# Will this change to a Trainium2 kernel pass its check?

The kernel runs 3 model parts in a row (pe, gru, lumina) on the 8 cores of one Trainium2 chip. It is written with Tile and Bass and kept as a source tree under src/, which a build step joins into one file. The check builds it, runs it in the instruction-level simulator with the race detector on, and compares the outputs with a reference. The source before the change passes.

## The change

~~~diff
--- a/src/pe/attention.py
+++ b/src/pe/attention.py
@@ -4,7 +4,7 @@
 PIECES = ((0, 512), (512, 768))
 BANKS_MAX, BANKS_SCORE, BANKS_OUT, BANKS_EARLY = banks.of("max")[::2], banks.of("score"), banks.of("out"), banks.of("tile")
 JOBS = [(j, h) for j in range(len(CHUNKS)) for h in range(2)]
-LEAD = 1
+SPARE = 9
 EARLY = 2
 LATER = (1, 3)
 class State:
@@ -12,11 +12,14 @@
         self.max_ring, self.score_ring = softmax.Pass(BANKS_MAX), softmax.Pass(BANKS_SCORE)
         self.early_ring = softmax.Pass(BANKS_EARLY)
         self.rows, self.scored, self.weighed, self.inverse, self.divided = {}, {}, {}, {}, {}
-        self.first, self.maxes = [], []
+        self.first, self.maxes, row = [], [], None
         for i, job in enumerate(JOBS):
             first, second, finish = max_units(k, self, job, self.early_ring if i < EARLY else self.max_ring)
-            (self.first if i < EARLY else self.maxes).extend(first)
-            self.maxes += [*second, finish]
+            self.first += first if i < EARLY else []
+            units = second if i < EARLY else first + second
+            self.maxes += [units[0], *([row] if row else []), *units[1:]]
+            row = finish
+        self.maxes.append(row)
     def early(self, k, count):
         for _ in range(count):
             self.first.pop(0)()
@@ -25,14 +28,15 @@
     j, h = job
     _, _, t0, n, _, _ = CHUNKS[j]
     tiles = n // P
+    m, marks = sb.pe_m1[:, h, 0:tiles], []
     def unit(t, i):
         k0, width = PIECES[i]
         softmax.max_unit(k, (ring, s.max_ring)[i], sb.pe_qa[:, h, t0 + t * P : t0 + (t + 1) * P], sb.pe_ka[:, h], k0, width, sb.pe_m2[:, h, t, i : i + 1])
+        if (t, i) == (tiles - 1, 1):
+            k.dve.after(*s.max_ring.read[s.max_ring.count - 1])
+            marks.append(k.dve.mark(nc.vector.reduce_max(out=m, in_=sb.pe_m2[:, h, 0:tiles], axis=AXIS.X)))
     def finish():
-        m = sb.pe_m1[:, h, 0:tiles]
-        k.dve.after(*s.max_ring.read[s.max_ring.count - 1])
-        mark = k.dve.mark(nc.vector.reduce_max(out=m, in_=sb.pe_m2[:, h, 0:tiles], axis=AXIS.X))
-        s.rows[job] = softmax.max_rows(k, m, mark, tiles, s.max_ring, sb.pe_qa[64:65, h, t0 : t0 + n], k.dve)
+        s.rows[job] = softmax.max_rows(k, m, marks[0], tiles, s.max_ring, sb.pe_qa[64:65, h, t0 : t0 + n], k.dve)
     return [lambda t=t: unit(t, 0) for t in range(tiles)], [lambda t=t: unit(t, 1) for t in range(tiles)], finish
 def units_of(job):
     tiles = 512 // CHUNKS[job[0]][3]
@@ -92,16 +96,17 @@
     for call in p.beside:
         maxes.pop(0)()
         call()
-    for _ in range(LEAD):
-        maxes.pop(0)()
+    beside = len(maxes)
     for i in range(len(units) + 2 + LATER[-1]):
         if i < len(units):
             score(k, s, *units[i])
-        if maxes:
+        if i in p.late:
+            p.late[i]()
+        while maxes and len(maxes) > beside - (i + 1) * beside / (len(units) - SPARE):
             maxes.pop(0)()
         if 2 <= i < len(units) + 2:
             job, t, tiles = units[i - 2]
-            k.pe.after(k.dve, p.values[min((t + tiles - 1) // 4, 2)])
+            k.pe.after(k.dve, p.values[2])
             value(k, s, job, t, tiles)
             if t + tiles == TILES:
                 later[i + LATER[0]] = lambda job=job: invert(k, s, job)
--- a/src/pe/first.py
+++ b/src/pe/first.py
@@ -125,16 +125,19 @@
     s.early(k, 1)
     f.value_product(1, 0, 1)
     s.early(k, 2)
+    f.value_product(1, 2, 3)
+    f.values(1)
     p = f.p
     k.norms, p.tables = f.n, f.tables[2]
-    def last():
-        k.pe.after(k.act, k.act.n)
-        f.angled(2, 0)
-        f.summed(2, 0, bank=project.BANK_SPARE)
-        f.values(1)
+    def value_product():
         f.value_product(2, 0, 1)
         p.last = f.marks[2]
-        f.values(2)
-    p.beside = (lambda: None, lambda: f.value_product(1, 2, 3), lambda: None, lambda: None, last)
+    def queries():
+        f.angled(2, 0)
+        k.pe.after(k.pool, k.cols)
+        f.summed(2, 0, bank=project.BANK_SPARE)
+    none = lambda: None
+    p.beside = (none, none, none, value_product, none, lambda: f.values(2))
+    p.late = {0: queries}
     return p, s
 
--- a/src/pe/layer.py
+++ b/src/pe/layer.py
@@ -34,6 +34,7 @@
     silu = mod.condition(k, (k.pool, k.cols))
     attention.run(k, projected, s)
     k.sp.after(k.pe, projected.last)
+    k.sp.after(k.pe, projected.turns[2, 0].turned)
     k.sp.after(k.dve, projected.turns[2, 0].raw)
     load.own_rows(k, loads.own)
     for key, out, in_ in (*load.down_weights(k)[4:], *lumina_load.mod_weights(k)[:1]):
~~~

## Review

The change reorders max units, drops LEAD, moves the queries of turn 2 to a late step and swaps a wait on k.act for one on k.pool. What does src/pe/attention.py look like before the change, and which waits stand there?

~~~text
$ cat -n src/pe/attention.py | sed -n '1,80p'
1	from src.common import banks, softmax, tables
2	from src.common.names import AXIS, P
3	from src.pe.config import CHUNKS, SCALE, TILES
4	PIECES = ((0, 512), (512, 768))
5	BANKS_MAX, BANKS_SCORE, BANKS_OUT, BANKS_EARLY = banks.of("max")[::2], banks.of("score"), banks.of("out"), banks.of("tile")
6	JOBS = [(j, h) for j in range(len(CHUNKS)) for h in range(2)]
7	LEAD = 1
8	EARLY = 2
9	LATER = (1, 3)
10	class State:
11	    def __init__(self, k):
12	        self.max_ring, self.score_ring = softmax.Pass(BANKS_MAX), softmax.Pass(BANKS_SCORE)
13	        self.early_ring = softmax.Pass(BANKS_EARLY)
14	        self.rows, self.scored, self.weighed, self.inverse, self.divided = {}, {}, {}, {}, {}
15	        self.first, self.maxes = [], []
16	        for i, job in enumerate(JOBS):
17	            first, second, finish = max_units(k, self, job, self.early_ring if i < EARLY else self.max_ring)
18	            (self.first if i < EARLY else self.maxes).extend(first)
19	            self.maxes += [*second, finish]
20	    def early(self, k, count):
21	        for _ in range(count):
22	            self.first.pop(0)()
23	def max_units(k, s, job, ring):
24	    sb, nc = k.sb, k.nc
25	    j, h = job
26	    _, _, t0, n, _, _ = CHUNKS[j]
27	    tiles = n // P
28	    def unit(t, i):
29	        k0, width = PIECES[i]
30	        softmax.max_unit(k, (ring, s.max_ring)[i], sb.pe_qa[:, h, t0 + t * P : t0 + (t + 1) * P], sb.pe_ka[:, h], k0, width, sb.pe_m2[:, h, t, i : i + 1])
31	    def finish():
32	        m = sb.pe_m1[:, h, 0:tiles]
33	        k.dve.after(*s.max_ring.read[s.max_ring.count - 1])
34	        mark = k.dve.mark(nc.vector.reduce_max(out=m, in_=sb.pe_m2[:, h, 0:tiles], axis=AXIS.X))
35	        s.rows[job] = softmax.max_rows(k, m, mark, tiles, s.max_ring, sb.pe_qa[64:65, h, t0 : t0 + n], k.dve)
36	    return [lambda t=t: unit(t, 0) for t in range(tiles)], [lambda t=t: unit(t, 1) for t in range(tiles)], finish
37	def units_of(job):
38	    tiles = 512 // CHUNKS[job[0]][3]
39	    return [(job, t, tiles) for t in range(0, TILES, tiles)]
40	def score(k, s, job, t, tiles):
41	    sb, (j, h) = k.sb, job
42	    _, _, t0, n, _, _ = CHUNKS[j]
43	    probs = (sb.pe_PT0, sb.pe_PT1)[h]
44	    if t == 0:
45	        k.pe.after(k.dve, s.rows[job])
46	    free = (k.pe, s.weighed.get((j - 1, h, t + tiles - 1)))
47	    keys = [sb.pe_ka[:, h, u * P : (u + 1) * P] for u in range(t, t + tiles)]
48	    s.scored[job, t] = softmax.score_unit(k, s.score_ring, sb.pe_qa[:, h, t0 : t0 + n], keys, n, SCALE, probs[:, t : t + tiles, 0:n], free)
49	def value(k, s, job, t, tiles):
50	    sb, (j, h) = k.sb, job
51	    n = CHUNKS[j][3]
52	    probs = (sb.pe_PT0, sb.pe_PT1)[h]
53	    if t == 0:
54	        k.pe.after(k.dve, s.divided.get((j - 1, h)))
55	    for u in range(t, t + tiles):
56	        s.weighed[j, h, u] = softmax.value_unit(k, sb.bank(BANKS_OUT[h])[:, 0:n], sb.pe_va[:, u, h * P : h * P + P], probs[:, u, 0:n], s.scored[job, t], u == 0, u == TILES - 1)
57	def invert(k, s, job):
58	    sb, (j, h) = k.sb, job
59	    n = CHUNKS[j][3]
60	    mine, sums = softmax.halves(h == 1)
61	    k.act.after(k.pe, s.weighed[j, h, TILES - 1])
62	    k.act.after(k.dve, s.divided.get((j - 1, h)))
63	    k.act.chain(softmax.log(k, sb.pe_ln[mine, 0:n], sb.bank(BANKS_OUT[h])[sums, 0:n]))
64	    s.inverse[job] = k.act.mark(softmax.inverse(k, sb.pe_rl[mine, 0:n], sb.pe_ln[mine, 0:n]))
65	def divide(k, s, job):
66	    sb, (j, h) = k.sb, job
67	    _, _, _, n, each, own = CHUNKS[j]
68	    mine = softmax.halves(h == 1)[0]
69	    src = sb.bank(BANKS_OUT[h])[mine, 0:n].rearrange("p (c w) -> p c w", w=each)
70	    rec = sb.pe_rl[mine, 0:n].rearrange("p (c w) -> p c w", w=each)
71	    k.dve.after(k.act, s.inverse[job])
72	    s.divided[job] = k.dve.mark(k.nc.vector.tensor_mul(sb.pe_mix[mine, :, own : own + each], src, rec))
73	    if h == 1:
74	        k.pool.after(k.dve, s.divided[job])
75	        k.x.scatter(f"mix{j}", sb.pe_mixall[:, :, own : own + each], sb.pe_mix[:, :, own : own + each])
76	def begin(k, p, n):
77	    for which in range(2):
78	        p.turns[0, which].hold(k.pe)
79	    k.pe.after(k.pool, p.blank)
80	    k.pe.after(k.act, n.copied[TILES - 1])
~~~

Those lines showed that each finish waits for the last max read, and that score waits on s.rows only at t == 0. They did not show the end of the file. What do begin and run do with p.beside, p.values and the later steps after line 80?

~~~text
$ cat -n src/pe/attention.py | sed -n '76,140p'
76	def begin(k, p, n):
77	    for which in range(2):
78	        p.turns[0, which].hold(k.pe)
79	    k.pe.after(k.pool, p.blank)
80	    k.pe.after(k.act, n.copied[TILES - 1])
81	    return State(k)
82	def run(k, p, s):
83	    for i in (1, 2):
84	        p.turns[i, 1].hold(k.pe)
85	    for which in range(2):
86	        k.pe.after(k.act, p.raw[2, which])
87	    k.pe.after(*s.early_ring.read[s.early_ring.count - 1])
88	    tables.use(k, tables.ATTENTION)
89	    maxes = s.maxes
90	    units = [unit for job in JOBS for unit in units_of(job)]
91	    later = {}
92	    for call in p.beside:
93	        maxes.pop(0)()
94	        call()
95	    for _ in range(LEAD):
96	        maxes.pop(0)()
97	    for i in range(len(units) + 2 + LATER[-1]):
98	        if i < len(units):
99	            score(k, s, *units[i])
100	        if maxes:
101	            maxes.pop(0)()
102	        if 2 <= i < len(units) + 2:
103	            job, t, tiles = units[i - 2]
104	            k.pe.after(k.dve, p.values[min((t + tiles - 1) // 4, 2)])
105	            value(k, s, job, t, tiles)
106	            if t + tiles == TILES:
107	                later[i + LATER[0]] = lambda job=job: invert(k, s, job)
108	                later[i + LATER[1]] = lambda job=job: divide(k, s, job)
109	        if i in later:
110	            later[i]()
111	    return s
~~~

The first lines of src/pe/attention.py showed max_units, score and value with their waits. What does src/pe/first.py define for value_product, angled, summed and values?

~~~text
$ cat -n src/pe/first.py | sed -n '1,80p'
1	from src.common import banks, rope
2	from src.common.warm import warm
3	from src.pe import attention, norm, project
4	from src.pe.config import CHUNKS, TILES, by_block
5	IDLE = {0: 10, 1: 3, 2: 3, 3: 3}
6	def blank(k, i):
7	    sb, j, h = k.sb, i // 2 % 2, i % 2
8	    cols = slice(640 * j, 640 * j + 640)
9	    part, value = ((sb.pe_qa[64:128, h, cols], 0.0), (sb.pe_ka[64:128, h, cols], 1.0), (sb.pe_va[:, 5 * h : 5 * h + 5, 64:192], 1.0))[i // 4]
10	    k.pool.after(k.pool, k.pool.n)
11	    return k.pool.chain(k.nc.gpsimd.memset(part, value))
12	class First:
13	    def __init__(self, k, loads):
14	        self.k, self.loads, self.n, self.p = k, loads, norm.Norm(), project.Chunks()
15	        self.angles, self.fold, self.marks, self.tables = rope.Tables(k.sb.pe_angx, project.BANK_SPARE), project.Fold(), {}, {}
16	    def stats(self, *tiles):
17	        for t in tiles:
18	            norm.stats(self.k, self.n, t, self.loads.x[t])
19	            norm.rows(self.k, self.n, t)
20	            if t <= 5:
21	                self.blank(t + 2)
22	    def blank(self, *parts):
23	        for i in parts:
24	            self.p.blank = blank(self.k, i)
25	    def scale(self, t):
26	        norm.scale(self.k, self.n, t)
27	    def turn(self, t):
28	        norm.turn(self.k, self.n, t, banks.of("tile"), project.BANK_SPARE, IDLE.get(t, 0))
29	    def bias(self):
30	        project.fold_bias(self.k, self.fold, self.loads.qkv, self.loads.early)
31	    def gain(self):
32	        project.fold_gain(self.k, self.fold, self.loads.early)
33	    def ready(self, i):
34	        self.k.pe.after(self.k.act, self.fold.bias)
35	        self.k.pe.after(self.k.act, self.n.copied[min(4 * i + 3, TILES - 1)])
36	        self.k.pe.after(self.k.dve, self.fold.scaled)
37	    def product(self, i, which):
38	        project.product(self.k, self.p, i, CHUNKS[i], which)
39	    def value_product(self, i, *tiles):
40	        self.marks[i] = project.value_product(self.k, self.p, i, CHUNKS[i], tiles)
41	    def values(self, i):
42	        project.values(self.k, self.p, i, CHUNKS[i], self.marks[i], self.fold.bias)
43	    def spread(self, i, *parts):
44	        sb, c = self.k.sb, CHUNKS[i]
45	        self.loads.angles.done(self.k.pool)
46	        jobs = [(sb.pe_angn[:, a, c[0] : c[0] + c[1]], by_block(out, c)) for a, out in enumerate((sb.pe_cosT, sb.pe_sinT))]
47	        self.make = self.angles.spread(self.k, jobs, parts)
48	    def table(self, i):
49	        self.tables[i] = self.make()
50	    def angled(self, i, which):
51	        project.angled(self.k, self.p, i, CHUNKS[i], self.tables[i], which)
52	    def summed(self, i, which, line=None, bank=None):
53	        project.summed(self.k, self.p, i, CHUNKS[i], which, line or self.k.act, bank)
54	def run(k, loads):
55	    f = First(k, loads)
56	    loads.consts.done(k.pe)
57	    f.blank(0, 1)
58	    f.stats(0, 1)
59	    f.scale(0)
60	    f.turn(0)
61	    f.stats(2)
62	    f.scale(1)
63	    f.turn(1)
64	    f.stats(3)
65	    f.bias()
66	    f.scale(2)
67	    f.turn(2)
68	    f.stats(4)
69	    f.scale(3)
70	    f.gain()
71	    f.turn(3)
72	    f.scale(4)
73	    f.stats(5)
74	    f.spread(0, 0, 1)
75	    f.stats(6)
76	    f.spread(0, 2, 3)
77	    warm(k, project.BANK_SPARE, 3)
78	    f.ready(0)
79	    f.product(0, 1)
80	    f.turn(4)
~~~

The first 80 lines of src/pe/first.py showed that product, value_product, values, angled and summed forward to project. What do angled, summed, value_product and values in src/pe/project.py write, in which banks, and what does each wait for?

~~~text
$ cat -n src/pe/project.py | sed -n '1,80p'
1	from src.common import banks, rope
2	from src.common.names import ACT, ALU, P
3	from src.pe.config import KC
4	BANK_Q, BANK_K, BANKS_TURN, BANK_V, BANK_SPARE = (banks.of(n) for n in ("q", "k", "pair", "v", "spare"))
5	class Fold:
6	    scaled = bias = 0
7	def fold_bias(k, f, weights, early):
8	    nc, sb = k.nc, k.sb
9	    weights.done(k.pe)
10	    early.done(k.pe)
11	    ps, pv = sb.bank(BANK_Q), sb.bank(BANK_K)[:, 0:P]
12	    for i in range(2):
13	        for c in range(KC):
14	            nc.tensor.matmul(ps[:, i : i + 1], lhsT=sb.w_qkv[:, i, c], rhs=sb.v_ba[:, c : c + 1], start=(c == 0), stop=False)
15	        inst = nc.tensor.matmul(ps[:, i : i + 1], lhsT=sb.v_bqkv[:, i], rhs=sb.k_ones[0:1, 0:1], start=False, stop=True)
16	    qk = k.pe.mark(inst)
17	    for c in range(KC):
18	        nc.tensor.matmul(pv, lhsT=sb.v_ba[:, c : c + 1].broadcast_to([P, P]), rhs=sb.w_qkv[:, 2, c], start=(c == 0), stop=False)
19	    f.qk, f.v = qk, k.pe.mark(nc.tensor.matmul(pv, lhsT=sb.k_ones[0:1, :], rhs=sb.v_bqkv[:, 2], start=False, stop=True))
20	    k.act.after(k.pe, f.v)
21	    f.bias = k.act.mark(nc.scalar.copy(sb.pe_cvb[:, :], pv))
22	def fold_gain(k, f, early):
23	    nc, sb, ps = k.nc, k.sb, k.sb.bank(BANK_Q)
24	    early.done(k.dve)
25	    gains = k.dve.mark(nc.vector.tensor_copy(sb.v_gaf[:, :], sb.v_ga[:, :]))
26	    k.dve.after(k.pe, f.qk)
27	    nc.vector.tensor_copy(sb.v_cqk[:, :], ps[:, 0:2])
28	    k.dve.after(k.pe, f.v)
29	    k.dve.after(k.dve, gains)
30	    for c in range(KC):
31	        inst = nc.vector.tensor_scalar_mul(sb.w_qkv[:, :, c], sb.w_qkv[:, :, c], sb.v_gaf[:, c : c + 1])
32	    f.scaled = k.dve.mark(inst)
33	class Chunks:
34	    def __init__(self):
35	        self.raw, self.angled, self.turns, self.values = {}, {}, {}, {}
36	def product(k, s, i, chunk, which):
37	    nc, sb = k.nc, k.sb
38	    _, _, t0, n, _, _ = chunk
39	    ps = sb.bank((BANK_Q, BANK_K)[which])[:, 0:n]
40	    k.pe.after(k.act, s.raw.get((i - 1, which)))
41	    for c in range(KC):
42	        inst = nc.tensor.matmul(ps, lhsT=sb.w_qkv[:, which, c], rhs=sb.pe_hT[:, c, t0 : t0 + n], start=(c == 0), stop=(c == KC - 1))
43	    k.act.after(k.pe, k.pe.mark(inst))
44	    k.act.after(k.dve, s.angled.get((i - 2, which)))
45	    s.raw[i, which] = k.act.mark(nc.scalar.activation(out=sb.pe_qb[:, i % 2, which, 0:n], in_=ps, func=ACT.Identity, bias=sb.v_cqk[:, which : which + 1], scale=1.0))
46	def value_product(k, s, i, chunk, tiles):
47	    nc, sb = k.nc, k.sb
48	    _, _, t0, n, _, _ = chunk
49	    ps = sb.bank(BANK_V)[:, 0:n]
50	    k.pe.after(k.dve, s.values.get(i - 1))
51	    for t in tiles:
52	        for c in range(KC):
53	            at = t0 + t * P
54	            inst = nc.tensor.matmul(ps[:, t * P : (t + 1) * P], lhsT=sb.pe_hT[:, c, at : at + P], rhs=sb.w_qkv[:, 2, c], start=(c == 0), stop=(c == KC - 1))
55	    return k.pe.mark(inst)
56	def angled(k, s, i, chunk, tables, which):
57	    sb = k.sb
58	    _, _, t0, n, _, _ = chunk
59	    cols, before = slice(t0, t0 + n), s.turns.get((i - 1, which))
60	    k.dve.after(k.act, tables)
61	    s.angled[i, which] = rope.products(
62	        k, sb.pe_qb[:, i % 2, which, 0:n], (k.act, s.raw[i, which]), sb.pe_cosT[:, cols], sb.pe_sinT[:, cols],
63	        sb.pe_t1[:, which, 0:n], sb.pe_t2[:, which, 0:n], before.turned if before else None,
64	    )
65	def summed(k, s, i, chunk, which, line, bank=None):
66	    sb = k.sb
67	    _, _, t0, n, _, _ = chunk
68	    cols, dst, before = slice(t0, t0 + n), (sb.pe_qa, sb.pe_ka)[which], s.turns.get((i - 1, which))
69	    if before:
70	        before.hold(k.pe)
71	    outs = [(slice(0, 64), dst[0:64, 0, cols], line), (slice(64, 128), dst[0:64, 1, cols], line)]
72	    bank = BANKS_TURN[which] if bank is None else bank
73	    s.turns[i, which] = rope.add(k, s.angled[i, which], bank, n, sb.pe_t1[:, which, 0:n], sb.pe_t2[:, which, 0:n], outs)
74	def values(k, s, i, chunk, mark, bias):
75	    nc, sb = k.nc, k.sb
76	    _, _, t0, n, _, _ = chunk
77	    ps = sb.bank(BANK_V)[:, 0:n].rearrange("p (t f) -> p t f", f=P)
78	    a, tiles = t0 // P, n // P
79	    k.dve.after(k.pe, mark)
80	    k.dve.after(k.act, bias)
~~~

The lines of attention.py named softmax.max_unit, max_rows, score_unit and value_unit without showing their waits. How does src/common/softmax.py keep the rings, their reads and the banks they free?

~~~text
$ cat -n src/common/softmax.py | sed -n '1,80p'
1	from src.common.names import ACT, AXIS, P
2	class Pass:
3	    def __init__(self, banks):
4	        self.banks, self.count, self.written, self.read = banks, 0, {}, {}
5	    def take(self, k):
6	        u = self.count
7	        self.count += 1
8	        if u >= len(self.banks):
9	            k.pe.after(*self.read[u - len(self.banks)])
10	        return u, self.banks[u % len(self.banks)]
11	def max_unit(k, ring, q, keys, k0, n, out):
12	    nc = k.nc
13	    u, bank = ring.take(k)
14	    ps = k.sb.bank(bank, -(-n // 512))
15	    for at in range(0, n, 512):
16	        m = min(512, n - at)
17	        inst = nc.tensor.matmul(ps[:, at : at + m], lhsT=q, rhs=keys[:, k0 + at : k0 + at + m], start=True, stop=True)
18	    ring.written[u] = k.pe.mark(inst)
19	    k.dve.after(k.pe, ring.written[u])
20	    ring.read[u] = (k.dve, k.dve.mark(nc.vector.reduce_max(out=out, in_=ps[:, 0:n], axis=AXIS.X)))
21	def max_rows(k, m, mark, count, ring, q_row, copier):
22	    nc = k.nc
23	    u, bank = ring.take(k)
24	    ps = k.sb.bank(bank)[64:65, 0 : count * P]
25	    k.pe.after(k.dve, mark)
26	    for i in range(count):
27	        inst = nc.tensor.matmul(ps[:, i * P : (i + 1) * P], lhsT=m[:, i : i + 1], rhs=k.sb.k_minus[:, :], start=True, stop=True)
28	    ring.written[u] = k.pe.mark(inst)
29	    copier.after(k.pe, ring.written[u])
30	    copy = nc.scalar.copy if copier is k.act else nc.vector.tensor_copy
31	    ring.read[u] = (copier, copier.mark(copy(q_row, ps)))
32	    return ring.read[u][1]
33	def score_unit(k, ring, q, keys, n, scale, probs, probs_free):
34	    nc = k.nc
35	    u, bank = ring.take(k)
36	    ps = k.sb.bank(bank)[:, 0 : len(keys) * n].rearrange("p (t n) -> p t n", n=n)
37	    for t, tile in enumerate(keys):
38	        inst = nc.tensor.matmul(ps[:, t], lhsT=tile, rhs=q, start=True, stop=True)
39	    ring.written[u] = k.pe.mark(inst)
40	    k.act.after(k.pe, ring.written[u])
41	    k.act.after(*probs_free)
42	    ring.read[u] = (k.act, k.act.mark(nc.scalar.activation(out=probs, in_=ps, func=ACT.Exp, scale=scale)))
43	    return ring.read[u][1]
44	def value_unit(k, out, values, probs, probs_mark, first, last):
45	    k.pe.after(k.act, probs_mark)
46	    return k.pe.mark(k.nc.tensor.matmul(out, lhsT=values, rhs=probs, start=first, stop=last))
47	def halves(odd):
48	    return (slice(64, 128), slice(0, 64)) if odd else (slice(0, 64), slice(64, 128))
49	def log(k, out, sums):
50	    return k.nc.scalar.activation(out=out, in_=sums, func=ACT.Ln)
51	def inverse(k, out, logs):
52	    return k.nc.scalar.activation(out=out, in_=logs, func=ACT.Exp, scale=-1.0)
~~~

The bank names max, score, out, tile and spare were used but not defined in the lines printed. Which bank numbers does src/common/banks.py give to max, score, out, tile, spare, v, q, k and pair?

~~~text
$ cat -n src/common/banks.py | sed -n '1,70p'
1	from src.common.stages import STAGES
2	ROWS = (
3	    ("tile", (0, 1), "start", "qkv", ()),
4	    ("q", (2,), "start", "qkv", ()),
5	    ("k", (3,), "start", "qkv", ()),
6	    ("pair", (4, 5), "start", "qkv", ()),
7	    ("v", (6,), "start", "qkv", ()),
8	    ("spare", (7,), "start", "qkv", ()),
9	    ("max", (0, 1, 2, 3), "qkv", "att", ("tile", "q", "k")),
10	    ("score", (4, 5), "att", "att", ()),
11	    ("out", (6, 7), "att", "att", ()),
12	    ("own", (2, 3), "wo", "wo", ()),
13	    ("wo", (0, 1, 2, 3), "wo", "wo", ("own",)),
14	    ("norm", (4, 5), "wo", "wo", ()),
15	    ("mod", (7,), "wo", "up", ()),
16	    ("warm_wo", (6,), "wo", "wo", ()),
17	    ("up", (0, 1, 2, 3, 6, 7, 4, 5), "up", "up", ("mod",)),
18	    ("down", (0, 1, 2, 3), "down", "down", ()),
19	    ("rows0", (4, 7), "gru_out", "gru_out", ()),
20	    ("gate_rx", (0, 1), "gru", "gru", ()),
21	    ("gate_z", (2, 3), "gru", "gru", ()),
22	    ("gate_h", (4,), "gru", "gru", ()),
23	    ("state", (5, 6), "down", "gru", ()),
24	    ("warm_gru", (7,), "gru", "gru", ()),
25	    ("shift", (7, 3), "gru", "gru", ("gate_z", "warm_gru")),
26	    ("angles", (1,), "gru", "gru", ("gate_rx",)),
27	    ("late", (1, 3), "gru", "gru_out", ("gate_rx", "gate_z", "shift", "angles")),
28	    ("norm_x", (0, 2), "gru_out", "l_in", ()),
29	    ("rows1_late", (5,), "gru_out", "l_in", ()),
30	    ("warm_in", (3,), "l_in", "l_in", ()),
31	    ("pack", (0, 1, 2), "l_qkv", "l_qkv", ()),
32	    ("mean", (3, 4, 5), "l_qkv", "l_qkv", ()),
33	    ("l_v", (6, 7), "l_qkv", "l_qkv", ()),
34	    ("l_score", (0, 1, 2), "l_att", "l_att", ()),
35	    ("l_max", (3, 4, 5), "l_att", "l_att", ()),
36	    ("l_out", (3, 4, 5), "l_att", "l_att", ("l_max",)),
37	    ("l_row", (6, 7), "l_att", "l_att", ()),
38	    ("warm_att", (7,), "l_att", "l_att", ("l_row",)),
39	    ("early", (7,), "l_att", "l_att", ("l_row", "warm_att")),
40	    ("part", (0, 1, 2, 6), "l_wo", "l_wo", ()),
41	    ("sum", (7, 0), "l_wo", "l_wo", ("part",)),
42	    ("rows1_early", (2,), "l_wo", "l_wo", ("part",)),
43	    ("l_norm", (3, 4), "l_wo", "l_wo", ()),
44	    ("warm_wo2", (5,), "l_wo", "l_wo", ()),
45	    ("gate", (0, 2), "l_ff", "l_ff", ()),
46	    ("gated", (1, 6), "l_ff", "l_ff", ()),
47	    ("part2", (3, 4, 5, 7), "l_down", "l_down", ()),
48	    ("sum2", (0, 6), "l_down", "l_down", ()),
49	    ("rows2", (1, 2), "l_down", "l_down", ()),
50	)
51	def checked(rows):
52	    stage, table = STAGES.index, {}
53	    for i, (name, banks, first, last, _) in enumerate(rows):
54	        for other, others, a, b, _ in rows[:i]:
55	            meet = stage(first) <= stage(b) and stage(a) <= stage(last) and set(banks) & set(others)
56	            assert not meet or other in rows[i][4], (other, name)
57	        table[name] = banks
58	    return table
59	TABLE = checked(ROWS)
60	def of(name):
61	    banks = TABLE[name]
62	    return banks[0] if len(banks) == 1 else banks
~~~

The change swaps a wait on k.act for one on k.pool at k.cols. What runs between k.cols, attention.run and the loads that follow in src/pe/layer.py?

~~~text
$ cat -n src/pe/layer.py | sed -n '1,65p'
1	from src.common import banks, consts, tables, vectors
2	from src.common.lines import Batch
3	from src.common.warm import warm
4	from src.gru import layer as gru_layer
5	from src.lumina import layer as lumina_layer
6	from src.lumina import load as lumina_load
7	from src.lumina import mod
8	from src.pe import attention, first, load, mlp, output, project
9	from src.pe.config import TILES
10	class Loads:
11	    def __init__(self, k):
12	        tc = k.tc
13	        self.early, self.late, self.consts, self.qkv = (Batch(tc, n) for n in ("early", "late", "consts", "qkv"))
14	        self.angles, self.own = Batch(tc, "angles"), Batch(tc, "own")
15	        self.x = [Batch(tc, f"x{t}") for t in range(TILES)]
16	def start(k):
17	    loads = Loads(k)
18	    load.x_and_weights(k, loads.x, loads.qkv)
19	    consts.load(k, loads.consts)
20	    tables.use(k, tables.GATES)
21	    vectors.load_early(k, loads.early)
22	    load.angles(k, loads.angles)
23	    vectors.load_late(k, loads.late)
24	    return loads
25	def run(k):
26	    nc, sb = k.nc, k.sb
27	    loads = start(k)
28	    loads.x[TILES - 1].done(k.sp)
29	    for key, out, in_ in (*load.output_weights(k), *load.up_weights(k), *load.down_weights(k)[:4]):
30	        k.stream.push(key, out, in_)
31	    projected, s = first.run(k, loads)
32	    k.pe.after(k.act, projected.tables)
33	    k.cols = vectors.turn(k, loads.late, project.BANK_SPARE)
34	    silu = mod.condition(k, (k.pool, k.cols))
35	    attention.run(k, projected, s)
36	    k.sp.after(k.pe, projected.last)
37	    k.sp.after(k.dve, projected.turns[2, 0].raw)
38	    load.own_rows(k, loads.own)
39	    for key, out, in_ in (*load.down_weights(k)[4:], *lumina_load.mod_weights(k)[:1]):
40	        k.stream.push(key, out, in_)
41	    warm(k, attention.BANKS_SCORE[1], 12)
42	    mod_loads = lumina_load.mod_weights(k)
43	    k.x.arrived(k.sp, "mix2")
44	    for (key, out, in_), free in zip(mod_loads[1:3], ((k.pe, s.weighed[2, 1, 9]), (k.dve, s.divided[2, 1]))):
45	        k.stream.push(key, out, in_, [free])
46	    x_mark = output.own_transposed(k, loads.own, (s.max_ring.read[s.max_ring.count - 1],) * 2)
47	    k.stream.push(*mod_loads[3], [(k.dve, x_mark)])
48	    def idle(i):
49	        if i == 0:
50	            k.pe.after(k.dve, s.divided[2, 1])
51	            mod.columns(k, silu, (6, 7))
52	            warm(k, banks.of("warm_wo"), 4)
53	        else:
54	            k.mod = mod.columns(k, silu, (0, 1, 2, 3, 4, 5, 8))
55	            warm(k, banks.of("warm_wo"), 4)
56	    h2 = output.run(k, x_mark, s, idle)
57	    tables.use(k, tables.GELU)
58	    act, x2_mark = mlp.up(k, h2, (mod.BANK, mod.send(k, k.mod, h2)))
59	    tables.use(k, tables.GATES)
60	    for line in (k.act, k.dve):
61	        k.x.departed(line, k.x.sent)
62	    gru_layer.prefetch(k, lumina_load.projection_weights(k))
63	    lumina_layer.prefetch_early(k)
64	    k.gains = mod.gains(k)
65	    entry = gru_layer.Entry(k, gru_layer.small_loads(k, [(k.pe, k.wo_done)]))
~~~

project.py lines 56 to 73 forward to rope.products and rope.add, which were not shown. Which waits and marks does src/common/rope.py set for products, add, hold, raw and turned?

~~~text
$ cat -n src/common/rope.py | sed -n '1,80p'
1	from src.common.names import P
2	class Tables:
3	    def __init__(self, wide, bank):
4	        self.wide, self.bank, self.turned, self.copied = wide, bank, 0, 0
5	    def spread(self, k, jobs, parts=range(4)):
6	        nc, copies = k.nc, [(i, h) for i in range(len(jobs)) for h in range(2)]
7	        k.pool.after(k.pe, self.turned)
8	        for i, h in (copies[part] for part in parts):
9	            angles = jobs[i][0]
10	            n = angles.shape[1]
11	            src = angles.unsqueeze(3).broadcast_to([P, n, 32, 2])
12	            spread = k.pool.mark(nc.gpsimd.tensor_copy(self.wide[:, 4 * i : 4 * i + n, h], src))
13	        return lambda: self.turn(k, jobs, spread)
14	    def turn(self, k, jobs, spread):
15	        nc, sb = k.nc, k.sb
16	        k.pe.after(k.pool, spread)
17	        k.pe.after(k.act, self.copied)
18	        ps = sb.bank_bf(self.bank)
19	        for i, (angles, _) in enumerate(jobs):
20	            for t in range(angles.shape[1]):
21	                src = self.wide[:, 4 * i + t].rearrange("p h i two -> p (h i two)")
22	                inst = nc.tensor.transpose(ps[:, (4 * i + t) * P : (4 * i + t + 1) * P], src, sb.k_ident[:, :])
23	        self.turned = k.pe.mark(inst)
24	        k.act.after(k.pe, self.turned)
25	        for i, (angles, out) in enumerate(jobs):
26	            cols = ps[:, 4 * i * P : (4 * i + angles.shape[1]) * P]
27	            self.copied = k.act.mark(nc.scalar.copy(out, cols.rearrange("p (t c b) -> p t c b", c=8, b=16)))
28	        return self.copied
29	class Turn:
30	    def __init__(self, raw, turned, read):
31	        self.raw, self.turned, self.read = raw, turned, read
32	    def hold(self, line):
33	        for pair in self.read:
34	            line.after(*pair)
35	def products(k, raw, raw_mark, cos, sin, t1, t2, free):
36	    k.dve.after(*raw_mark)
37	    k.dve.after(k.pe, free)
38	    k.nc.vector.tensor_mul(t1, raw, cos)
39	    return k.dve.mark(k.nc.vector.tensor_mul(t2, raw, sin))
40	def add(k, mark, bank, n, t1, t2, outs):
41	    nc, sb = k.nc, k.sb
42	    ps = sb.bank(bank)[:, 0:n]
43	    k.pe.after(k.dve, mark)
44	    nc.tensor.matmul(ps, lhsT=sb.k_ident[:, :], rhs=t1, start=True, stop=False)
45	    turned = k.pe.mark(nc.tensor.matmul(ps, lhsT=sb.k_turn[:, :], rhs=t2, start=False, stop=True))
46	    read = []
47	    for rows, dst, line in outs:
48	        line.after(k.pe, turned)
49	        read.append((line, line.mark((nc.scalar.copy if line is k.act else nc.vector.tensor_copy)(dst, ps[rows]))))
50	    return Turn(mark, turned, read)
~~~

layer.py named vectors.turn with BANK_SPARE and k.cols, and the chunk counts were used without their definitions. Where are k.cols, CHUNKS and TILES set in src/?

~~~text
$ grep -rnE 'k\.cols|def turn|CHUNKS =|TILES =|OWN =|\.turned|\.raw\b|def hold|\.values\b|p\.last|projected\.' src
src/pe/first.py:27:    def turn(self, t):
src/pe/first.py:42:        project.values(self.k, self.p, i, CHUNKS[i], self.marks[i], self.fold.bias)
src/pe/first.py:119:    f.values(0)
src/pe/first.py:134:        f.values(1)
src/pe/first.py:136:        p.last = f.marks[2]
src/pe/first.py:137:        f.values(2)
src/pe/norm.py:7:        self.stats, self.roots, self.rows, self.turned, self.copied = {}, {}, {}, {}, {}
src/pe/norm.py:26:    k.dve.after(k.pe, s.turned.get(t - 4))
src/pe/norm.py:30:def turn(k, s, t, banks, spare, idle):
src/pe/norm.py:38:    s.turned[t] = k.pe.mark(inst)
src/pe/norm.py:41:    k.act.after(k.pe, s.turned[t])
src/pe/config.py:4:TILES = TOKENS // P
src/pe/config.py:5:OWN = TOKENS // CORES
src/pe/config.py:8:CHUNKS = ((0, 4, 0, 512, 64, 0), (4, 4, 512, 512, 64, 64), (8, 2, 1024, 256, 32, 128))
src/pe/output.py:22:    k.dve.after(k.pool, k.cols)
src/pe/layer.py:32:    k.pe.after(k.act, projected.tables)
src/pe/layer.py:33:    k.cols = vectors.turn(k, loads.late, project.BANK_SPARE)
src/pe/layer.py:34:    silu = mod.condition(k, (k.pool, k.cols))
src/pe/layer.py:36:    k.sp.after(k.pe, projected.last)
src/pe/layer.py:37:    k.sp.after(k.dve, projected.turns[2, 0].raw)
src/pe/mlp.py:53:    def turn(self, chunks):
src/pe/mlp.py:59:        self.turned = k.pe.mark(inst)
src/pe/mlp.py:62:        k.act.after(k.pe, self.turned)
src/pe/project.py:35:        self.raw, self.angled, self.turns, self.values = {}, {}, {}, {}
src/pe/project.py:40:    k.pe.after(k.act, s.raw.get((i - 1, which)))
src/pe/project.py:45:    s.raw[i, which] = k.act.mark(nc.scalar.activation(out=sb.pe_qb[:, i % 2, which, 0:n], in_=ps, func=ACT.Identity, bias=sb.v_cqk[:, which : which + 1], scale=1.0))
src/pe/project.py:50:    k.pe.after(k.dve, s.values.get(i - 1))
src/pe/project.py:62:        k, sb.pe_qb[:, i % 2, which, 0:n], (k.act, s.raw[i, which]), sb.pe_cosT[:, cols], sb.pe_sinT[:, cols],
src/pe/project.py:63:        sb.pe_t1[:, which, 0:n], sb.pe_t2[:, which, 0:n], before.turned if before else None,
src/pe/project.py:84:    s.values[i] = k.dve.mark(inst)
src/pe/plan.py:3:X_TILES = W_DN + 45056
src/pe/attention.py:86:        k.pe.after(k.act, p.raw[2, which])
src/pe/attention.py:104:            k.pe.after(k.dve, p.values[min((t + tiles - 1) // 4, 2)])
src/gru/state.py:8:def turn_part(k, part, matrix, parity, first, last):
src/gru/state.py:33:def turn(k, g, s, zh, new, between):
src/common/rope.py:4:        self.wide, self.bank, self.turned, self.copied = wide, bank, 0, 0
src/common/rope.py:7:        k.pool.after(k.pe, self.turned)
src/common/rope.py:14:    def turn(self, k, jobs, spread):
src/common/rope.py:23:        self.turned = k.pe.mark(inst)
src/common/rope.py:24:        k.act.after(k.pe, self.turned)
(48 lines in all)
~~~

The bank table gave max 0 to 3, score 4 and 5, out 6 and 7, v 6, spare 7, and project.py line 79 made values wait for PE. The queries of turn 2 now follow the first score, so overlapping bytes matter. Where does src/pe/plan.py place pe_PT0, pe_PT1, pe_qb, pe_t1, pe_t2, pe_cosT and pe_hT?

~~~text
$ cat -n src/pe/plan.py | sed -n '1,80p'
1	from src.common.names import BF, F32, P
2	W_QKV, W_O, W_UP, W_DN, A0 = 4096, 10240, 26624, 92160, 157696
3	X_TILES = W_DN + 45056
4	DN_HEAD = 16
5	ROWS = (
6	    ("w_qkv", W_QKV, (P, 3, 8, P), BF, "start", "qkv"),
7	    ("w_o", W_O, (P, 8, 1024), BF, "start", "wo"),
8	    ("w_up", W_UP, (P, 8, 8, 512), BF, "start", "up"),
9	    ("w_dn", W_DN, (P, DN_HEAD, 1024), BF, "start", "down"),
10	    ("w_dn_tail", W_DN + DN_HEAD * 2048, (P, 32 - DN_HEAD, 1024), BF, "att", "down"),
11	    ("pe_x", X_TILES, (P, 10, 1024), BF, "start", "qkv"),
12	    ("pe_hT", A0, (P, 8, 1280), BF, "start", "qkv"),
13	    ("pe_hn", W_DN + 32768, (P, 4, 1024), BF, "start", "qkv"),
14	    ("pe_qb", A0 + 20736, (P, 2, 2, 512), BF, "start", "qkv"),
15	    ("pe_t1", A0 + 26624, (P, 2, 512), BF, "start", "qkv"),
16	    ("pe_t2", W_DN + 40960, (P, 2, 512), BF, "start", "qkv"),
17	    ("pe_cvb", A0 + 28672, (P, P), F32, "start", "qkv"),
18	    ("pe_qa", A0 + 29184, (P, 2, 1280), BF, "start", "att"),
19	    ("pe_ka", A0 + 34304, (P, 2, 1280), BF, "start", "att"),
20	    ("pe_va", A0 + 39424, (P, 10, 256), BF, "start", "att"),
21	    ("pe_cosT", A0 + 44544, (P, 1280), BF, "start", "qkv"),
22	    ("pe_sinT", A0 + 47104, (P, 1280), BF, "start", "qkv"),
23	    ("pe_mixall", A0 + 49664, (P, 8, 160), BF, "start", "wo"),
24	    ("v_bqkv", A0 + 53504, (1, 3, P), BF, "start", "qkv"),
25	    ("pe_angn", A0 + 52224, (P, 2, 10, 32), BF, "start", "qkv"),
26	    ("pe_angx", W_DN + 43008, (P, 8, 2, 32, 2), BF, "start", "qkv"),
27	    ("pe_PT0", A0, (P, 10, 512), BF, "att", "att"),
28	    ("pe_PT1", A0 + 10240, (P, 10, 512), BF, "att", "att"),
29	    ("pe_m2", A0 + 20480, (P, 2, 4, 2), F32, "att", "att"),
30	    ("pe_m1", A0 + 20608, (P, 2, 4), BF, "att", "att"),
31	    ("pe_ln", A0 + 20672, (P, 512), F32, "att", "att"),
32	    ("pe_rl", A0 + 22720, (P, 512), F32, "att", "att"),
33	    ("pe_mix", A0 + 24768, (P, 8, 160), BF, "att", "wo"),
34	    ("pe_xo", A0 + 44544, (P, 2, 1024), BF, "att", "att"),
35	    ("pe_xT", A0 + 52224, (P, 8, 160), BF, "att", "wo"),
36	    ("pe_x2", A0, (P, 8, 160), F32, "wo", "down"),
37	    ("pe_x2b", A0 + 5120, (P, 8, 160), BF, "wo", "wo"),
38	    ("pe_c", A0 + 7680, (P, 8, 160), F32, "wo", "wo"),
39	    ("pe_sq", A0 + 12800, (P, 8, 160), BF, "wo", "wo"),
40	    ("pe_h2", A0 + 15360, (P, 8, 160), BF, "wo", "up"),
41	    ("pe_rstd", A0 + 17920, (P, 2, 160), F32, "wo", "wo"),
42	    ("pe_hid", A0 + 29184, (P, 32, 160), BF, "up", "down"),
43	    ("pe_y0", A0 + 19200, (P, 8, 160), BF, "down", "l_att"),
44	    ("pe_y0n", A0 + 21760, (P, 2, 1024), BF, "down", "l_qkv"),
45	)
~~~

plan.py put pe_hT under pe_PT0 and pe_PT1, pe_qb under pe_ln, pe_t1 under pe_mix, pe_t2 under w_dn_tail. layer.py line 33 set k.cols through vectors.turn, whose body was not shown. In vectors.turn, which engine reads the spare bank before k.cols is marked?

~~~text
$ cat -n src/common/vectors.py | sed -n '40,57p'
40	        batch.load(engine, sb.v_bqkv[:, i], ins[name][:].rearrange("(r p) -> r p", r=1))
41	def load_late(k, batch):
42	    ins, engine = k.ins, k.nc.sync
43	    for name, n in LIST:
44	        batch.load(engine, k.sb.v_rows[COL[name][0] : COL[name][0] + n, :], rows_of(ins[name]))
45	    for name, a, b in HEADS:
46	        at = COL[name][0]
47	        for i, src in enumerate((a, b)):
48	            batch.load(engine, k.sb.v_rows[at : at + 1, 64 * i : 64 * i + 64], ins[src][:].rearrange("(r p) -> r p", r=1))
49	def turn(k, batch, bank):
50	    nc, sb = k.nc, k.sb
51	    n = N_ALL
52	    ps = sb.bank_bf(bank)[:, 0:n]
53	    batch.done(k.pe)
54	    k.act.after(k.pe, k.pe.mark(nc.tensor.transpose(ps, sb.v_rows[0:n, :], sb.k_ident[0:n, 0:n])))
55	    k.pool.after(k.act, k.act.mark(nc.scalar.copy(sb.v_cols[:, 0:n], ps)))
56	    nc.gpsimd.tensor_mul(sb.v_bols[:, :], col(k, "pe_b_o", 0, 8), col(k, "pe_ls_a", 0, 8))
57	    return k.pool.chain(nc.gpsimd.tensor_mul(sb.v_bdls[:, :], col(k, "pe_b_down", 0, 8), col(k, "pe_ls_m", 0, 8)))
~~~

In vectors.py line 55 ACT copies the spare bank and the pool waits for that copy before line 57 marks k.cols, so the pool wait covers it. plan.py put pe_xo over pe_cosT and w_dn_tail over pe_t2, and layer.py loads both after its SP waits. Which queue does src/pe/load.py use for own_rows, and which destinations do own_rows and down_weights have?

~~~text
$ cat -n src/pe/load.py | sed -n '1,60p'
1	from concourse import bass
2	from src.pe.config import TILES
3	from src.pe.plan import DN_HEAD
4	def x_and_weights(k, tiles, weights):
5	    names = iter(enumerate(("pe_w_q", "pe_w_k", "pe_w_v")))
6	    for t in range(TILES):
7	        tiles[t].load(k.nc.sync, k.sb.pe_x[:, t], k.ins["pe_x"][t * 128 : (t + 1) * 128, :])
8	        if t in (1, 2, 3):
9	            i, name = next(names)
10	            weights.load(k.nc.sync, k.sb.w_qkv[:, i], k.ins[name][:, :].rearrange("(p k) n -> p k n", k=8))
11	def angles(k, batch):
12	    for i, name in enumerate(("pe_cos", "pe_sin")):
13	        batch.load(k.nc.sync, k.sb.pe_angn[:, i], k.ins[name][:, :].rearrange("(t p) d -> p t d", p=128))
14	def own_rows(k, batch):
15	    nc, sb = k.nc, k.sb
16	    x = k.ins["pe_x"][:, :].rearrange("(i c b) d -> c i b d", c=8, b=16)
17	    mine = x[bass.ds(k.pid, 1)]
18	    batch.load(nc.sync, sb.pe_xo[:, 0], mine[0:1, 0:8].squeeze(0))
19	    batch.load(nc.sync, sb.pe_xo[0:32, 1], mine[0:1, 8:10].squeeze(0))
20	def output_weights(k):
21	    src = k.ins["pe_w_o"][:, :].rearrange("(k p) n -> p k n", p=128)
22	    return [(f"w_o{i}", k.sb.w_o[:, 4 * i : 4 * i + 4], src[:, 4 * i : 4 * i + 4]) for i in range(2)]
23	def up_weights(k):
24	    src = k.ins["pe_w_up"][:, :].rearrange("(k p) (g n) -> p g k n", p=128, n=512)
25	    return [(f"w_up{g}", k.sb.w_up[:, g], src[:, g]) for g in range(8)]
26	def down_weights(k):
27	    src = k.ins["pe_w_down"][:, :].rearrange("(j p) n -> p j n", p=128)
28	    head = DN_HEAD // 4
29	    out = [(f"w_dn{g}", k.sb.w_dn[:, 4 * g : 4 * g + 4], src[:, 4 * g : 4 * g + 4]) for g in range(head)]
30	    for g in range(head, 8):
31	        at = 4 * g - DN_HEAD
32	        out.append((f"w_dn{g}", k.sb.w_dn_tail[:, at : at + 4], src[:, 4 * g : 4 * g + 4]))
33	    return out
~~~

Arithmetic: 38 max entries minus 6 leaves 32; 50 scores minus 9 gives 41 steps. Rows 1 to 5 are taken by steps 5, 16, 28, 34 and 39, before scores 10, 20, 30, 40, 45. Does the changed kernel pass?

## Verdict

1. The change delays each max row except the last by one unit, paces the 32 entries left at a rate of 32 per 41 steps, moves chunk 2's query turn behind the first score, and moves the value products earlier.
2. Rows: job 0's row is the sixth entry, taken before score 0. The paced pops put each later row before its first score. pe_m1 and pe_m2 are reused two jobs later, after the delayed row made PE wait for the reduction and DVE wait for PE (softmax.py 25, 29).
3. Bank 7: formerly PE waited for the whole of ACT. Now it waits for k.cols; vectors.py 55 makes the pool wait for ACT's copy, and layer.py 32 covers the tables. The first value in bank 7 follows a later ACT score mark.
4. Bank 6: values(1) precedes value_product(2) (project.py 50). Each value waits for values[2].
5. Bytes: pe_hT under pe_PT0 is last read by value_product(2), before score 0. pe_qb under pe_ln and pe_t1 under pe_mix are rewritten after weighed marks, later on PE than the turn, which waited for DVE (rope.py 43).
6. Chunk 2 queries are first read near step 26, after score-ring waits covering ACT's copies.
7. Loads over pe_t2 and pe_cosT: projected.last no longer covers the turn; the added SP wait does, heaviest risk, closed.
8. Waits name earlier marks: no cycle seen. The detector's rules stayed unread; passing is likely.

Forecast: passes.

## The check

~~~text
tile_stack_pe_gru_lumina.py: 47 modules, 2088 lines
Relative error of output 0 in the simulator: 2.944e-03
Relative error of output 1 in the simulator: 4.073e-03
Relative error of output 2 in the simulator: 4.553e-03
1 passed
~~~

## What the pass rests on

The check passed with relative errors up to 4.553e-03. The open point is how the detector judges accesses that no wait orders but that finish apart in time. Which files in lib/concourse define RaceCondition or the detector?

~~~text
$ grep -rnE 'RaceCondition|race_detect|RaceDetect|vector.?clock' lib/concourse
(library or docs, not printed)
~~~

The attention code as changed now lies in src/. Is the added SP wait in src/pe/layer.py on its own line between the projected.last wait and the raw wait?

~~~text
$ cat -n src/pe/layer.py | sed -n '30,46p'
30	        k.stream.push(key, out, in_)
31	    projected, s = first.run(k, loads)
32	    k.pe.after(k.act, projected.tables)
33	    k.cols = vectors.turn(k, loads.late, project.BANK_SPARE)
34	    silu = mod.condition(k, (k.pool, k.cols))
35	    attention.run(k, projected, s)
36	    k.sp.after(k.pe, projected.last)
37	    k.sp.after(k.pe, projected.turns[2, 0].turned)
38	    k.sp.after(k.dve, projected.turns[2, 0].raw)
39	    load.own_rows(k, loads.own)
40	    for key, out, in_ in (*load.down_weights(k)[4:], *lumina_load.mod_weights(k)[:1]):
41	        k.stream.push(key, out, in_)
42	    warm(k, attention.BANKS_SCORE[1], 12)
43	    mod_loads = lumina_load.mod_weights(k)
44	    k.x.arrived(k.sp, "mix2")
45	    for (key, out, in_), free in zip(mod_loads[1:3], ((k.pe, s.weighed[2, 1, 9]), (k.dve, s.divided[2, 1]))):
46	        k.stream.push(key, out, in_, [free])
~~~

The listing showed that layer.py line 37 holds the added wait. plan.py puts w_dn_tail at W_DN plus 32768 and pe_t2 at W_DN plus 40960. Does taking line 37 away make the check report a race?

Line 37 of src/pe/layer.py makes the SP queue wait for the PE matmuls of the query turn of chunk 2, the second of which reads pe_t2 at W_DN plus 40960. The second tail load, of 4 rows of 2048 bytes, starts at W_DN plus 32768 plus 8192, the same byte. Since the change projected.last is marked before that turn, and the raw mark covers the DVE writes before it, not the PE read. Without the line the load is unordered with the PE read, so the race detector should report it.

~~~diff
--- a/src/pe/layer.py
+++ b/src/pe/layer.py
@@ -34,7 +34,6 @@
     silu = mod.condition(k, (k.pool, k.cols))
     attention.run(k, projected, s)
     k.sp.after(k.pe, projected.last)
-    k.sp.after(k.pe, projected.turns[2, 0].turned)
     k.sp.after(k.dve, projected.turns[2, 0].raw)
     load.own_rows(k, loads.own)
     for key, out, in_ in (*load.down_weights(k)[4:], *lumina_load.mod_weights(k)[:1]):
~~~

data race: the detector should report a RaceCondition between a DMA write of w_dn_tail on the SP queue and the PE matmul of rope.add that reads pe_t2, at the bytes from W_DN plus 40960.

~~~text
tile_stack_pe_gru_lumina.py: 47 modules, 2087 lines
E   concourse.bass_interp.WorkerRaceCondition: Worker process crashed during simulation: 1 (exit code 1), 2 (exit code 1), 3 (exit code 1), 4 (exit code 1), 5 (exit code 1), 6 (exit code 1), 7 (exit code 1), 8 (exit code 1)
E   Worker 1 raised bass_rust.RaceCondition: Single-core race (core 0)
E   WRITE(timed_kernel/w_dn_tail_121) without proper synchronization with prior op READ(timed_kernel/pe_t2_127) which is PE instruction #313, but this WRITE is only synchronized with PE instructions through #310. The current op is SDMA packets on HWDGE queue of SP (qSPDynamicHW) engines 0,1,2,3,4,5,6,7,8,9,10,11,12,13,14,15 (#47 on engine 0).
E   Prior Instruction I-976 :  PE Matmult out=[dt.float32@psum_banks_set+3584:[[4096, 128], [1, 256]]] in=[dt.bfloat16@timed_kernel/pe_t2_127_set:[[1024, 128], [1, 256]], dt.bfloat16@timed_kernel/k_mats_101_set+128:[[512, 128], [1, 128]]] start_tensor_calc=False stop_tensor_calc=True tile_size=(128, 128) tile_position=(0, 0)  update:S[line_pe]++1 layer=timed_kernel
E   Current Instruction I-1464 :  SP DMACopy wait:S[stream_3]>=32 out=[dt.bfloat16@timed_kernel/w_dn_tail_121_set+4096:[[16384, 128], [1024, 4], [1, 1024]]] in=[dt.bfloat16@pe_w_down_set+2621440:[[1024, 128], [131072, 4], [1, 1024]]] queue=qSPDynamicHW mode=Copy oob_is_err=True cce_op=AluOpType.bypass single_packet=False ant_dge_precooked=True  update:S[stream_3]+=16 layer=timed_kernel
E   Prior READ AP: PhysicalAccessPattern(ap=[[1024, 128], [1, 256]], offset=0, dtype=dt.bfloat16, dynamic_ap_info=None, memref='timed_kernel/pe_t2_127', memsetref='timed_kernel/pe_t2_127_set', shape_register=None, bass_ap=None)
E   Current WRITE AP: PhysicalAccessPattern(ap=[[16384, 128], [1024, 4], [1, 1024]], offset=4096, dtype=dt.bfloat16, dynamic_ap_info=None, memref='timed_kernel/w_dn_tail_121', memsetref='timed_kernel/w_dn_tail_121_set', shape_register=None, bass_ap=None)
E   Shadow view of prior READ:506
E   Shadow view of current WRITE:622
E   Prior Instruction Traceback:
E     File "test_sim_stack_pe_gru_lumina.py", line 1161, in test_tile_stack_pe_gru_lumina
E       _rtest()
E     File "test_sim_stack_pe_gru_lumina.py", line 867, in test_tile_stack_pe_gru_lumina
E       _ret = tile_stack_pe_gru_lumina_kernel(tc, ins, outs)
E     File "src/main.py:36, in tile_stack_pe_gru_lumina_kernel
E       schedule__run(k)
E     File "src/schedule.py:15, in schedule__run
E       schedule__stages(k)
E     File "src/schedule.py:20, in schedule__stages
E       y, entry, angles = pe_layer__run(k)
E     File "src/pe/layer.py:35, in pe_layer__run
E       pe_attention__run(k, projected, s)
E     File "src/pe/attention.py:104, in pe_attention__run
E       p.late[i]()
E     File "src/pe/first.py:138, in queries
E       f.summed(2, 0, bank=pe_project__BANK_SPARE)
E     File "src/pe/first.py:53, in summed
E       pe_project__summed(self.k, self.p, i, pe_config__CHUNKS[i], which, line or self.k.act, bank)
E     File "src/pe/project.py:73, in pe_project__summed
E       s.turns[i, which] = common_rope__add(k, s.angled[i, which], bank, n, sb.pe_t1[:, which, 0:n], sb.pe_t2[:, which, 0:n], outs)
E     File "src/common/rope.py:45, in common_rope__add
E       turned = k.pe.mark(nc.tensor.matmul(ps, lhsT=sb.k_turn[:, :], rhs=t2, start=False, stop=True))
E   Current Instruction Traceback:
E     File "test_sim_stack_pe_gru_lumina.py", line 1161, in test_tile_stack_pe_gru_lumina
E       _rtest()
E     File "test_sim_stack_pe_gru_lumina.py", line 867, in test_tile_stack_pe_gru_lumina
E       _ret = tile_stack_pe_gru_lumina_kernel(tc, ins, outs)
E     File "src/main.py:36, in tile_stack_pe_gru_lumina_kernel
E       schedule__run(k)
E     File "src/schedule.py:15, in schedule__run
...
E     File "src/common/stream.py:14, in push
E       self.sp.e.dma_start(out=out, in_=in_).then_inc(self.sems[lane], 16)
E   caused by RuntimeError: in instruction I-1464: OpDebugInfo(OpDebugInfoData { op_name: None, tensorizer_id: None, filename: Some("tile_stack_pe_gru_lumina.py"), lineno: Some(119), bass_funcname: Some("common_stream__Stream.push"), kernel_name: Some("test_tile_stack_pe_gru_lumina:timed_kernel"), 
E   (The other workers' errors are in this exception's `raised`, and on stderr.)
1 failed
~~~

## Why

The change puts the query turn of chunk 2 on PE after value_product(2, 0, 1), whose mark is projected.last. The turn's second matmul in src/common/rope.py reads pe_t2, whose bytes lie inside w_dn_tail in src/pe/plan.py. With the SP wait on turns[2, 0].turned in src/pe/layer.py the check passed; without it the check reported a RaceCondition: the w_dn_tail DMA was synchronized with PE only through #310, while the read was #313. The runs do not isolate the other orders, such as the k.cols wait or the paced max rows. In the source before the change and in the version that passed, SP waited for a PE mark at or after that matmul before loading w_dn_tail; in the version that failed, its waits covered only earlier PE instructions.

Read before the verdict: src/pe/attention.py:1-80, src/pe/attention.py:76-140, src/pe/first.py:1-80, src/pe/project.py:1-80, src/common/softmax.py:1-80, src/common/banks.py:1-70, src/pe/layer.py:1-65, src/common/rope.py:1-80, src/pe/plan.py:1-80, src/common/vectors.py:40-57, src/pe/load.py:1-60.
